# Will this change to a Trainium2 kernel pass its check?

The kernel runs 3 model parts in a row (dino, conformer, roberta) on the 8 cores of one Trainium2 chip. It is written with Tile and Bass and kept as a source tree under src/, which a build step joins into one file. The check builds it, runs it in the instruction-level simulator with the race detector on, and compares the outputs with a reference. The source before the change passes.

## The change

~~~diff
--- a/src/common/norm.py
+++ b/src/common/norm.py
@@ -22,10 +22,8 @@
     sums, minus = (area.tile([P, 2], F32, name=name) for name in ("sums", "minus"))
     for i, (func, scale) in enumerate(((ACTF.Square, n**-0.5), (ACTF.Identity, 1.0 / n))):
         nc.scalar.mul(minus[:, i : i + 1], x[:, 0:1], -scale)
-        last = nc.scalar.activation(
-            junk[:], x[:], func, bias=minus[:, i : i + 1], scale=scale, accum_out=sums[:, i : i + 1]
-        )
-    return sums[:, 0:1], sums[:, 1:2], last
+        nc.scalar.activation(junk[:], x[:], func, bias=minus[:, i : i + 1], scale=scale, accum_out=sums[:, i : i + 1])
+    return sums[:, 0:1], sums[:, 1:2]
 def finish_by_act(nc, area, x, square, mean, eps):
     minus_var, full_mean = column(area, "minus_var", 1), column(area, "full_mean", 1)
     nc.vector.scalar_tensor_tensor(minus_var[:], mean, mean, square, op0=ALU.mult, op1=ALU.subtract)
--- a/src/conformer/mlp_1.py
+++ b/src/conformer/mlp_1.py
@@ -16,8 +16,9 @@
     for i in (2, 1):
         c.blocks[i].load(c.nc.gpsimd, c.ins)
     load_rotary(c, c.nc.gpsimd)
-def own_slot(c):
+def own_slot(c, stored):
     nc = c.nc
+    c.load("w_q", "w_v", behind=stored(), depth=2)
     c.table(ACTF.Sqrt)
     for i in (0, 2):
         turn_block(c, i)
@@ -40,8 +41,7 @@
         turn.read(k, k % 2 == 1)
     yield
     junk = c.area("normed").tile([P, D], BF16, name="junk", tag="xh", bufs=2)
-    *c.by_act, last = moments_by_act(nc, c.area("small"), junk, c.xs[1])
-    c.load("w_f1down", "w_k", "w_q", "w_v", behind=last)
+    c.by_act = moments_by_act(nc, c.area("small"), junk, c.xs[1])
     yield
     c.mlp1 = Mlp(c, "f1", None, c.h1)
     c.own_up = c.mlp1.up_begin(0, c.bank("own_up", [P, 2 * BANK]))
@@ -50,8 +50,8 @@
     yield
 def mlp_1(c, store_last_layer):
     nc, xs = c.nc, c.xs
+    store_last_layer()
     c.load("w_o0")
-    store_last_layer()
     load_free_rows(c, nc.gpsimd)
     open_first_block(c)
     keep_tiles(c)
--- a/src/conformer/plan.py
+++ b/src/conformer/plan.py
@@ -16,7 +16,7 @@
     "conformer.x": Span(92160, 8192, "oproj", "mlp_1"),
     "conformer.probs": Span(92160, 8192, "attend", "attend"),
     "conformer.pick": Span(100352, 4608, "mlp_1", "mlp_2"),
-    "conformer.w_k": Span(104960, 16384, "hand_over", "conv"),
+    "conformer.w_k": Span(104960, 16384, "down", "conv"),
     "conformer.w_q": Span(121344, 16384, "hand_over", "conv"),
     "conformer.w_v": Span(137728, 16384, "hand_over", "conv"),
     "conformer.recv": Span(154112, 8192, "mlp_1", "attend"),
--- a/src/dino/down.py
+++ b/src/dino/down.py
@@ -10,7 +10,7 @@
         steps += [(tiles[i - lag], 0)] if i >= lag else []
     return steps
 ONWARD_TILES = sum(n for _, n in OUT_CHUNKS[:ONWARD_CHUNKS])
-FIRST_STEPS = interleave(range(ONWARD_TILES), 3)
+FIRST_STEPS = interleave(range(ONWARD_TILES), 4)
 LAST_STEPS = interleave(range(ONWARD_TILES, KT), KT - ONWARD_TILES)
 def multiply(k, m, part, acc):
     weight = lambda f: k.weight(f"w_down{f // DR}").at(f % DR)[:, m * P : (m + 1) * P]
@@ -54,7 +54,8 @@
         k, (m0, n) = self.k, OUT_CHUNKS[c]
         cols, here = slice(m0 * P, (m0 + n) * P), slice(0, n * P)
         onward = c < ONWARD_CHUNKS
-        copy(k.nc, False, k.onward.tiles[0][:, cols] if onward else k.rest_rows[:], self.turned[c][:, 0, here])
+        rows = k.onward.tiles[0][:, cols] if onward else k.rest_rows[:]
+        k.rows_stored = copy(k.nc, False, rows, self.turned[c][:, 0, here])
         if onward:
             k.onward.send(cols, "rows_sent")
         copy(k.nc, True, k.extra_rows[:, cols], self.turned[c][0:TE, 1, here])
--- a/src/schedule.py
+++ b/src/schedule.py
@@ -51,9 +51,10 @@
         tc.no_sync_barrier()
         with tc.manual_schedule():
             enter("down")
+            c.load("w_f1down", "w_k", depth=2)
             rest = down(d)
             enter("hand_over")
-            own = own_slot(c)
+            own = own_slot(c, lambda: d.rows_stored)
             for _ in rest:
                 next(own)
             enter("mlp_1")
~~~

## Review

The change moves the loads of w_f1down, w_k, w_q and w_v earlier, shifts the span of conformer.w_k to start at down, and raises a lag from 3 to 4. This read of src/schedule.py is to find out in what order the phases are issued.

~~~text
$ cat -n src/schedule.py | sed -n '1,80p'
1	import contextlib
2	from src.common.arena import Span
3	from src.common.base import ENG
4	from src.common.machine import Machine
5	from src.common.rows import DieTiles, PairRows, RowsOut
6	from src.conformer import plan as conformer_plan
7	from src.conformer.attend import attention as conformer_attention
8	from src.conformer.config import Conformer
9	from src.conformer.conv import convolution
10	from src.conformer.mlp_1 import mlp_1, own_slot
11	from src.conformer.mlp_1 import prepare as prepare_conformer
12	from src.conformer.mlp_2 import mlp_2
13	from src.dino import plan as dino_plan
14	from src.dino.attention import attention as dino_attention
15	from src.dino.config import ONWARD_CHUNKS, Dino
16	from src.dino.down import close_rows, down
17	from src.dino.gate_up import gate_up
18	from src.dino.ln1 import ln1
19	from src.dino.oproj import oproj_and_ln2
20	from src.roberta import plan as roberta_plan
21	from src.roberta.config import Roberta
22	from src.roberta.layers import layers, store
23	from src.roberta.start import prepare as prepare_roberta
24	STAGES = (*dino_plan.STAGES, *conformer_plan.STAGES, *roberta_plan.STAGES)
25	CONSTANTS = {"common.const": Span(0, 2048, STAGES[0], STAGES[-1])}
26	AREAS = {**CONSTANTS, **dino_plan.AREAS, **conformer_plan.AREAS, **roberta_plan.AREAS}
27	BANKS = {**dino_plan.BANKS, **conformer_plan.BANKS}
28	PAIR_PARTS = {"x_low": (0, 512), "x_high": (512, 1024)}
29	FIRST_BURST = 26
30	def run(tc, ins, outs):
31	    with contextlib.ExitStack() as stack:
32	        m = Machine(tc, stack, AREAS, BANKS, STAGES)
33	        d, c, r = (kind(m, ins[kind.name], out) for kind, out in zip((Dino, Conformer, Roberta), outs))
34	        for layer in (d, c, r):
35	            layer.rows_out = RowsOut(m, layer.name, layer.out)
36	        m.stream.add([*dino_plan.weights(d), *conformer_plan.weights(c), *roberta_plan.weights(r)])
37	        all_stages(m, d, c, r)
38	def all_stages(m, d, c, r):
39	    tc, enter = m.tc, m.arena.enter
40	    enter("ln1")
41	    ln1(d)
42	    enter("attention")
43	    dino_attention(d)
44	    with tc.manual_schedule(engines={ENG.PE, ENG.SP}):
45	        with tc.manual_schedule(engines={ENG.Activation, ENG.DVE}):
46	            enter("oproj")
47	            d.onward = DieTiles(m, conformer_plan.input_tiles(c), ONWARD_CHUNKS)
48	            oproj_and_ln2(d)
49	            enter("gate_up")
50	            gate_up(d, lambda: first_of_conformer(m, c))
51	        tc.no_sync_barrier()
52	        with tc.manual_schedule():
53	            enter("down")
54	            rest = down(d)
55	            enter("hand_over")
56	            own = own_slot(c)
57	            for _ in rest:
58	                next(own)
59	            enter("mlp_1")
60	            close_rows(d)
61	            mlp_1(c, d.rows_out.store)
62	            enter("attend")
63	            conformer_attention(c)
64	            enter("conv")
65	            c.rows_out.onward = PairRows(m, roberta_plan.input_tile(r), PAIR_PARTS)
66	            convolution(c)
67	            enter("mlp_2")
68	            mlp_2(c, lambda: first_of_roberta(m, r))
69	            enter("layer_0")
70	            c.rows_out.store()
71	            layers(r)
72	            store(r)
73	            m.exchange.close()
74	def first_of_conformer(m, c):
75	    prepare_conformer(c)
76	    m.stream.depth = 3
77	    c.load("w_f1up")
78	def first_of_roberta(m, r):
79	    prepare_roberta(r)
80	    m.stream.burst(FIRST_BURST)
~~~

The lines show the order: down(d) is called at line 54 and may return a generator, hand_over is entered at 55, own_slot at 56 and mlp_1 at 61. What does src/dino/down.py do before its first yield?

~~~text
$ cat -n src/dino/down.py | sed -n '1,80p'
1	from src.common.base import ALU, BF16, P
2	from src.common.evacuate import copy
3	from src.dino.config import DR, FT, KT, ONWARD_CHUNKS, OUT_CHUNKS, PART_TILES, TE, TL, extra_row
4	from src.dino.params import vec
5	from src.dino.plan import row_tiles
6	def interleave(tiles, lag):
7	    steps = []
8	    for i in range(len(tiles) + lag):
9	        steps += [(tiles[i], 1)] if i < len(tiles) else []
10	        steps += [(tiles[i - lag], 0)] if i >= lag else []
11	    return steps
12	ONWARD_TILES = sum(n for _, n in OUT_CHUNKS[:ONWARD_CHUNKS])
13	FIRST_STEPS = interleave(range(ONWARD_TILES), 3)
14	LAST_STEPS = interleave(range(ONWARD_TILES, KT), KT - ONWARD_TILES)
15	def multiply(k, m, part, acc):
16	    weight = lambda f: k.weight(f"w_down{f // DR}").at(f % DR)[:, m * P : (m + 1) * P]
17	    k.pe.sum(acc, weight, lambda f: k.hid[:, part, f, :], range(FT))
18	def send_part(k, m, acc):
19	    copy(k.nc, True, k.parts[:, m, :], acc)
20	    i, at = divmod(m, PART_TILES)
21	    if at == PART_TILES - 1:
22	        tiles = slice(i * PART_TILES, m + 1)
23	        k.exchange.to_pair(f"part{i}", (k.parts_got[:, tiles, :], k.parts[:, tiles, :]), sent="part_sent")
24	        k.exchange.wait(f"part{i}", [k.parts_got[:, tiles, :]])
25	def finish_tile(k, m, acc):
26	    y, rest, scale = k.area("keep").tile([P, TL], BF16, name="y", bufs=3), k.residual[:, m, :], vec(k, "ls_m", m)
27	    for out, sums in ((rest, k.parts_got[:, m, :]), (y[:], acc)):
28	        k.nc.vector.scalar_tensor_tensor(out=out, in0=sums, scalar=scale, in1=rest, op0=ALU.mult, op1=ALU.add)
29	    return y
30	class Down:
31	    def __init__(self, k):
32	        self.k, self.ready, self.turned = k, [], {}
33	    def step(self, m, part, bank):
34	        acc = self.k.bank(bank)[:, 0:TL]
35	        multiply(self.k, m, part, acc)
36	        if part:
37	            send_part(self.k, m, acc)
38	        self.leave()
39	        if not part:
40	            self.ready.append((m, finish_tile(self.k, m, acc)))
41	    def leave(self):
42	        if not self.ready:
43	            return
44	        (m, y), k = self.ready.pop(), self.k
45	        c, (m0, n) = next((c, chunk) for c, chunk in enumerate(OUT_CHUNKS) if chunk[0] <= m < sum(chunk))
46	        if m == m0:
47	            self.turned[c] = k.bank("turned", [P, 2, 512], BF16)
48	        at = slice((m - m0) * P, (m - m0 + 1) * P)
49	        k.pe.transpose(self.turned[c][:, 0, at], y[:, 0:P])
50	        k.pe.transpose(self.turned[c][0:TE, 1, at], y[:, P:TL])
51	        if m == m0 + n - 1:
52	            self.store(c)
53	    def store(self, c):
54	        k, (m0, n) = self.k, OUT_CHUNKS[c]
55	        cols, here = slice(m0 * P, (m0 + n) * P), slice(0, n * P)
56	        onward = c < ONWARD_CHUNKS
57	        copy(k.nc, False, k.onward.tiles[0][:, cols] if onward else k.rest_rows[:], self.turned[c][:, 0, here])
58	        if onward:
59	            k.onward.send(cols, "rows_sent")
60	        copy(k.nc, True, k.extra_rows[:, cols], self.turned[c][0:TE, 1, here])
61	def send_images(k, extra):
62	    width, own = ONWARD_TILES * P, lambda r: slice(P * r, P * (r + 1))
63	    if not extra:
64	        k.rows_out.send(lambda r: (own(r), slice(0, width)), lambda r: k.onward.tiles[0][:])
65	        return
66	    k.rows_out.send(lambda r: (own(r), slice(width, KT * P)), lambda r: k.rest_rows[:])
67	    k.rows_out.send(lambda r: (slice(extra_row(r), extra_row(r) + TE), slice(0, KT * P)), lambda r: k.extra_rows[:])
68	def down(k):
69	    row_tiles(k)
70	    d = Down(k)
71	    for m, part in FIRST_STEPS:
72	        d.step(m, part, "down")
73	    def rest():
74	        for m, part in LAST_STEPS:
75	            d.step(m, part, "late")
76	            if (m, part) == (KT - 1, 1):
77	                send_images(k, False)
78	            yield
79	        d.leave()
80	        send_images(k, True)
~~~

The order of the stages down, hand_over and mlp_1 is known from src/schedule.py lines 53 to 61. In src/conformer/mlp_1.py, which statements of own_slot run before its first yield, and where do its loads and moments_by_act stand?

~~~text
$ cat -n src/conformer/mlp_1.py | sed -n '1,80p'
1	from src.common.base import ACTF, ALU, BANK, BF16, P
2	from src.common.norm import finish_by_act, moments_by_act
3	from src.conformer.attend import keep_warm
4	from src.conformer.config import D, EPS, NT
5	from src.conformer.mlp import Mlp
6	from src.conformer.params import (
7	    double_rotary, load_free_rows, load_rotary, make_blocks, make_constants, more_taps, turn_block, turn_vectors,
8	)
9	from src.conformer.plan import keep_tiles, open_first_block, token_tiles
10	from src.conformer.residual import count_rows, finish_stats, root, turn_of
11	VECTORS = ("g_f1", "b_f1")
12	def prepare(c):
13	    make_blocks(c)
14	    make_constants(c)
15	    c.blocks[0].load(c.nc.scalar, c.ins)
16	    for i in (2, 1):
17	        c.blocks[i].load(c.nc.gpsimd, c.ins)
18	    load_rotary(c, c.nc.gpsimd)
19	def own_slot(c):
20	    nc = c.nc
21	    c.table(ACTF.Sqrt)
22	    for i in (0, 2):
23	        turn_block(c, i)
24	    c.h1 = token_tiles(c, 1)
25	    yield
26	    st = count_rows(c, c.xs[0])
27	    yield
28	    own_norm = root(c, st)
29	    yield
30	    turn = turn_of(c, c.xs[0], own_norm, VECTORS, c.h1[0])
31	    turn.norm(0, 2)
32	    turn.norm(2, 6)
33	    yield
34	    turn.turn_block(0, 2)
35	    turn.read(0, False)
36	    turn.read(1, True)
37	    yield
38	    turn.turn_block(2, 6)
39	    for k in range(2, NT):
40	        turn.read(k, k % 2 == 1)
41	    yield
42	    junk = c.area("normed").tile([P, D], BF16, name="junk", tag="xh", bufs=2)
43	    *c.by_act, last = moments_by_act(nc, c.area("small"), junk, c.xs[1])
44	    c.load("w_f1down", "w_k", "w_q", "w_v", behind=last)
45	    yield
46	    c.mlp1 = Mlp(c, "f1", None, c.h1)
47	    c.own_up = c.mlp1.up_begin(0, c.bank("own_up", [P, 2 * BANK]))
48	    for k in range(2):
49	        c.own_up[1](k)
50	    yield
51	def mlp_1(c, store_last_layer):
52	    nc, xs = c.nc, c.xs
53	    c.load("w_o0")
54	    store_last_layer()
55	    load_free_rows(c, nc.gpsimd)
56	    open_first_block(c)
57	    keep_tiles(c)
58	    mlp = c.mlp1
59	    mlp.hidden_tiles(c.area("mlp_1"))
60	    turns = {}
61	    def normed(j, norm):
62	        turns[j] = turn_of(c, xs[j], norm, VECTORS, c.h1[j])
63	        turns[j].norm(0, NT)
64	    def turned(j, act=True):
65	        for k in (0, 4):
66	            turns[j].turn_block(k, 4)
67	        for k in range(NT):
68	            turns[j].read(k, act and k >= 4)
69	    (own_dst, own), (next_dst, next_one) = c.own_up, mlp.up_begin(1)
70	    for k in range(2, 6):
71	        own(k)
72	    normed(1, finish_by_act(nc, c.area("small"), xs[1], *c.by_act, c.consts.eps[EPS]))
73	    turned(1)
74	    normed(2, root(c, count_rows(c, xs[2])))
75	    for emit, k in ((own, 6), (own, 7), (next_one, 0), (next_one, 1), (next_one, 2), (next_one, 3)):
76	        emit(k)
77	    counted = count_rows(c, xs[3])
78	    turned(2)
79	    for k in range(4, NT):
80	        next_one(k)
~~~

The lines showed FIRST_STEPS before down returns, and own_slot as a generator whose body starts after one step of rest. conformer.w_k covers bytes 104960 to 121344. Which spans of src/dino/plan.py lie over 104960 to 121344 in the stages gate_up, down and hand_over?

~~~text
$ cat -n src/dino/plan.py | sed -n '1,80p'
1	import concourse.bass as bass
2	from src.common.arena import Banks, Span
3	from src.common.base import BF16, CORES, F32, P
4	from src.common.exchange import Block
5	from src.common.stream import Weight, row_pieces
6	from src.dino.config import (
7	    D, DR, E, FC, FT, G, H, HD, KT, NC, NDR, NFC, NT, ONWARD_CHUNKS, OUT_CHUNKS, PART_TILES, T, TE, TG, TL, VW,
8	    chunk_row,
9	)
10	STAGES = ("ln1", "attention", "oproj", "ln2", "gate_up", "down", "hand_over")
11	AREAS = {
12	    "dino.keep": Span(2048, 8192, "ln1", "hand_over"),
13	    "dino.early": Span(10240, 49152, "ln1", "ln2"),
14	    "dino.last_w": Span(10240, 12288, "gate_up", "hand_over"),
15	    "dino.att": Span(59392, 75104, "ln1", "attention"),
16	    "dino.ln1": Span(134496, 29120, "ln1", "ln1"),
17	    "dino.exps": Span(134496, 12288, "attention", "attention"),
18	    "dino.exact": Span(146784, 16832, "attention", "attention"),
19	    "dino.squares": Span(163616, 6912, "ln1", "ln1"),
20	    "dino.x2": Span(163616, 6912, "attention", "gate_up"),
21	    "dino.exact_more": Span(170528, 5440, "attention", "attention"),
22	    "dino.late": Span(59392, 32768, "oproj", "hand_over"),
23	    "dino.late_w": Span(104960, 49152, "oproj", "gate_up"),
24	    "dino.ln2": Span(154112, 8960, "oproj", "gate_up"),
25	    "dino.rows": Span(154112, 4096, "down", "hand_over"),
26	    "dino.w_o": Span(175968, 36864, "ln1", "oproj"),
27	    "dino.down_w": Span(175968, 36864, "ln2", "hand_over"),
28	}
29	W_SLOT = KT * FC * 2
30	MLP_BANKS = {f"b{i}": Banks(i) for i in range(8)}
31	BANKS = {
32	    "ln1": {
33	        **{f"turned{i}": Banks(i) for i in range(2)},
34	        **{name: Banks(2 + 2 * i, places=2) for i, name in enumerate(("q01", "k01", "qk2"))},
35	    },
36	    "attention": {"score0": Banks(0, 2), "score1": Banks(2, 2), "acc": Banks(4, 3), "side": Banks(7)},
37	    **dict.fromkeys(("oproj", "ln2", "gate_up"), MLP_BANKS),
38	    "down": {"down": Banks(2, places=5), "turned": Banks(0, places=2)},
39	    "hand_over": {
40	        "turned": Banks(0, places=2), "late": Banks(2, places=2), "one": Banks(4, places=2), "own_up": Banks(6, 2),
41	    },
42	}
43	RING = 6
44	UB = 4
45	FIRST_BLOCK = Block(*(f"chunk{c}" for c in range(NC)), "mixA", "mixB")
46	SECOND_BLOCK = Block(
47	    *(f"h2_{g}" for g in range(G)), *(f"part{i}" for i in range(KT // PART_TILES)), "part_sent", "rows", "rows_sent",
48	)
49	def keep_tiles(k):
50	    area = k.area("keep")
51	    k.gotA = area.tile([P, 8, TL], BF16, name="gotA")
52	    k.gotB = area.tile([P, 8, TL], BF16, name="gotB")
53	    k.bias_qkv = area.tile([P, 5], F32, name="bias_qkv")
54	def attention_tiles(k):
55	    area = k.area("att")
56	    k.h = area.tile([P, NT, KT, P], BF16, name="h")
57	    half = k.h[:, NC - 1, :, :].rearrange("p (two j) n -> p two (j n)", two=2)
58	    half = [half[:, i, :].rearrange("p (j n) -> p j n", n=E) for i in range(2)]
59	    k.h_own = [k.h[:, c, :, :] for c in range(NC - 1)] + [half[0]]
60	    k.h_peer = [k.h[:, NC + c, :, :] for c in range(NC - 1)] + [half[1]]
61	    k.exchange.open(FIRST_BLOCK, [k.h, k.gotA, k.gotB])
62	    k.w_qkv = area.tile([P, KT, 3 * HD], BF16, name="w_qkv")
63	    k.q01, k.k01, k.qk2, k.kq2 = (area.tile([P, T], BF16, name=n) for n in ("q01", "k01", "qk2", "kq2"))
64	    k.v = area.tile([P, NT, H, VW], BF16, name="v")
65	    k.mix = area.tile([P, NT, H, E], BF16, name="mix")
66	    k.mixA = area.tile([P, T], BF16, name="mixA")
67	    k.mixB = area.tile([E, T], BF16, name="mixB")
68	    k.inv = area.tile([P, 2 * NT], F32, name="inv")
69	    k.mix_exact = area.tile([P, H * NT, E], BF16, name="mix_exact")
70	    k.nc.gpsimd.memset(k.mix_exact[:], 0.0)
71	    k.nc.gpsimd.memset(k.v[:, :, :, E:VW], 1.0)
72	    area = k.area("ln1")
73	    k.xt = [area.tile([P, D], BF16, name=f"xt{c}") for c in range(NC)]
74	    k.ln1_row = area.tile([1, 2, D], BF16, name="ln1_row")
75	    k.bias_row = area.tile([1, 3, HD], BF16, name="bias_row")
76	def score_tiles(k):
77	    k.exp_ring = [k.area("exps").tile([P, 2, UB * P], BF16, name=f"exp{i}") for i in range(RING)]
78	    k.score_ps = [k.bank(f"score{i}", [P, 2, 512]) for i in range(2)]
79	    k.acc_ps, k.side_ps = k.bank("acc", [P, 3, 512]), k.bank("side")
80	    k.x2 = k.area("x2").tile([P, KT, TL], F32, name="x2")
~~~

dino.late_w covers 104960 to 154112 from oproj to gate_up; conformer.w_k now takes the first 16384 of these bytes at down. How does src/common/arena.py end one span and accept the next tenant after it?

~~~text
$ cat -n src/common/arena.py | sed -n '1,80p'
1	from typing import NamedTuple
2	from src.common.base import BYTES, F32
3	SBUF_BYTES = 212832
4	ALIGN = 32
5	BANK_BYTES = 2048
6	N_BANKS = 8
7	class Span(NamedTuple):
8	    at: int
9	    size: int
10	    first: str
11	    last: str
12	class Banks(NamedTuple):
13	    first: int
14	    width: int = 1
15	    places: int = 1
16	def size_of(shape, dtype):
17	    n = BYTES[dtype]
18	    for s in shape[1:]:
19	        n *= s
20	    return -(-n // ALIGN) * ALIGN
21	def check_plan(spans, banks, when):
22	    for stage, plan in banks.items():
23	        taken = [b for first, width, places in plan.values() for b in range(first, first + width * places)]
24	        if len(taken) > len(set(taken)) or max(taken, default=0) >= N_BANKS:
25	            raise ValueError(f"stage {stage} has too many PSUM banks, or uses one twice")
26	    seen = []
27	    for name, (at, size, first, last) in spans.items():
28	        if at % ALIGN or at < 0 or at + size > SBUF_BYTES or when[first] > when[last]:
29	            raise ValueError(f"area {name} is misplaced")
30	        for other, lo, hi, a, b in seen:
31	            if at < hi and lo < at + size and when[first] <= b and a <= when[last]:
32	                raise ValueError(f"areas {name} and {other} share bytes in one stage")
33	        seen.append((name, at, at + size, when[first], when[last]))
34	class Area:
35	    def __init__(self, arena, name):
36	        self.arena, self.name = arena, name
37	        self.at, self.size, self.first, self.last = arena.plan[name]
38	        self.used, self.places = 0, {}
39	    def tile(self, shape, dtype, name, tag=None, bufs=1):
40	        n, tag = size_of(shape, dtype), tag or name
41	        if tag not in self.places:
42	            self.places[tag] = (self.room(n * bufs)[1], n, bufs)
43	        byte, size, bufs = self.places[tag]
44	        if n > size or (bufs > 1 and n < size):
45	            raise ValueError(f"{name} has another size than the first tile {tag}")
46	        return self.place(shape, dtype, name, byte, **({} if bufs == 1 else {"tag": f"{self.name}.{tag}", "bufs": bufs}))
47	    def room(self, size, byte=None):
48	        if byte is None:
49	            byte, self.used = self.used, self.used + size
50	        if byte + size > self.size:
51	            raise ValueError(f"area {self.name} has no room for {size} bytes at {byte}")
52	        return self, byte
53	    def place(self, shape, dtype, name, byte=0, **how):
54	        self.room(size_of(shape, dtype) * how.get("bufs", 1), byte)
55	        self.arena.check_stage(self)
56	        return self.arena.sbuf.tile(shape, dtype, name=name, offset=self.at + byte, **how)
57	class FreeBanks:
58	    def __init__(self, pool):
59	        self.pool, self.free, self.held = pool, list(range(N_BANKS)), {}
60	    def take(self, shape, dtype=F32, n=1):
61	        starts = [b for b in self.free if n == 1 or (b % 2 == 0 and b + 1 in self.free)]
62	        first = min(starts, key=lambda b: max(self.free.index(b + i) for i in range(n)))
63	        for i in range(n):
64	            self.free.remove(first + i)
65	        t = bank_tile(self.pool, shape, dtype, f"b{first}", first, n)
66	        self.held[id(t)] = (t, range(first, first + n))
67	        return t
68	    def release(self, t):
69	        self.free.extend(self.held.pop(id(t))[1])
70	    def order(self):
71	        ((_, (held,)),) = self.held.values()
72	        self.free.sort(key=lambda b: (b // 2 != held // 2, b))
73	def bank_tile(pool, shape, dtype, name, first, width, **how):
74	    if size_of(shape, dtype) > width * BANK_BYTES or first + width > N_BANKS:
75	        raise ValueError(f"{name} does not fit into its PSUM banks")
76	    return pool.tile(shape, dtype, name=name, offset=first * BANK_BYTES, **how)
77	class Arena:
78	    def __init__(self, tc, stack, spans, banks, stages):
79	        self.stages = {s: i for i, s in enumerate(stages)}
80	        check_plan(spans, banks, self.stages)
~~~

src/common/arena.py line 32 rejects areas that share bytes in one stage; with late_w ended at gate_up the new span raises no such error, and tiles pass to a pool at a fixed offset. Which other lines of src/ call moments_by_act or name rows_stored, and which use nc.sync?

~~~text
$ grep -rnE 'moments_by_act|rows_stored|def to_pair|def send|def store|nc\.sync|by_act|\.hold\(|stream\.held|rows_sent|part_sent' src
src/dino/params.py:25:def store_ln1_params(k, bank):
src/dino/down.py:18:def send_part(k, m, acc):
src/dino/down.py:23:        k.exchange.to_pair(f"part{i}", (k.parts_got[:, tiles, :], k.parts[:, tiles, :]), sent="part_sent")
src/dino/down.py:53:    def store(self, c):
src/dino/down.py:59:            k.onward.send(cols, "rows_sent")
src/dino/down.py:61:def send_images(k, extra):
src/dino/down.py:83:    k.exchange.sent("part_sent", [k.parts])
src/dino/down.py:85:    k.exchange.sent("rows_sent", [k.onward.tiles[0], k.rest_rows, k.extra_rows])
src/dino/side_jobs.py:48:        def store():
src/dino/project.py:28:    def store(self):
src/dino/project.py:49:    def store(self):
src/dino/plan.py:47:    *(f"h2_{g}" for g in range(G)), *(f"part{i}" for i in range(KT // PART_TILES)), "part_sent", "rows", "rows_sent",
src/dino/attention.py:49:    def store():
src/dino/ln1.py:22:        load = k.nc.sync.dma_start(out=k.xt[c][0:n], in_=k.ins["x"][first : first + n, :])
src/dino/ln1.py:54:    def store_a(self):
src/dino/ln1.py:56:    def store_b(self, on_act=False):
src/dino/ln1.py:58:    def send(self):
src/common/norm.py:20:def moments_by_act(nc, area, junk, x):
src/common/norm.py:29:def finish_by_act(nc, area, x, square, mean, eps):
src/common/stream.py:60:                self.nc.sync.dma_start(out=dst, in_=src).then_inc(sem, 16)
src/common/rows.py:9:    def send(self, block_of, src_of, sem="rows", **how):
src/common/rows.py:14:        self.m.exchange.send(plan, "rows_sent", **how)
src/common/rows.py:17:    def store(self, view=None):
src/common/rows.py:20:            self.stores.add(self.m.nc.sync.dma_start(out=view(self.out), in_=view(self.image)))
src/common/rows.py:25:    def send(self, cols, sent):
src/common/machine.py:19:        self.sync_rank = self.nc.sync.partition_id()
src/common/vectors.py:26:    def store(self, nc, bank):
src/common/exchange.py:33:    def send(self, plan, sent=None, half=False, sources=None):
src/common/exchange.py:65:    def to_pair(self, name, *copies, **how):
src/roberta/layers.py:95:def store(k):
src/roberta/norm.py:5:def send_sums(k, site, X, ch, u, last=False):
src/roberta/plan.py:32:    *("rows%d%d" % key for key in GATHERS), "rows_sent",
src/conformer/mlp_1.py:2:from src.common.norm import finish_by_act, moments_by_act
src/conformer/mlp_1.py:43:    *c.by_act, last = moments_by_act(nc, c.area("small"), junk, c.xs[1])
src/conformer/mlp_1.py:72:    normed(1, finish_by_act(nc, c.area("small"), xs[1], *c.by_act, c.consts.eps[EPS]))
src/conformer/mlp.py:105:                c.stream.hold(c.pe.last)
src/conformer/project.py:28:def send_queries(c, src):
src/conformer/mlp_2.py:14:    c.stream.hold(mlp.silu(0, dst))
src/conformer/mlp_2.py:46:    c.exchange.sent("rows_sent", [rows])
src/conformer/plan.py:38:    *(f"halo{g}" for g in range(len(HALO_TILES))), "sent", "rows", "rows_sent",
(43 lines in all)
~~~

moments_by_act has one caller, src/conformer/mlp_1.py line 43; the sync queue carries stream loads (src/common/stream.py 60), the loads of src/dino/ln1.py 22 and the store of src/common/rows.py 20; rows_stored is absent before the change. How does src/common/rows.py issue that store, and how does it send?

~~~text
$ cat -n src/common/rows.py | sed -n '1,60p'
1	from src.common.base import BF16, ENG
2	from src.common.order import Disjoint
3	from src.common.routes import arms_of
4	class RowsOut:
5	    def __init__(self, m, name, out, onward=None):
6	        self.m, self.out, self.onward = m, out, onward
7	        self.image = m.nc.dram_tensor(f"{name}_rows", list(out.shape), BF16)
8	        self.stores = Disjoint(m.tc, "disjoint parts of the output")
9	    def send(self, block_of, src_of, sem="rows", **how):
10	        def plan(rank):
11	            (rows, cols), src = block_of(rank), src_of(rank)
12	            onward = self.onward.transfers(rank, rows, cols, src) if self.onward else []
13	            return [*onward, (0, self.image[rows, cols], src, sem)]
14	        self.m.exchange.send(plan, "rows_sent", **how)
15	    def arrived(self, sem="rows", part=None):
16	        self.m.exchange.wait(sem, [self.image if part is None else part])
17	    def store(self, view=None):
18	        view = view or (lambda t: t[:, :])
19	        for _ in arms_of(self.m.tc, 0, ENG.SP):
20	            self.stores.add(self.m.nc.sync.dma_start(out=view(self.out), in_=view(self.image)))
21	class DieTiles:
22	    def __init__(self, m, tiles, times):
23	        self.m, self.tiles, self.times, self.sent = m, tiles, times, 0
24	        self.sems = [f"x{j}" for j in range(1, len(tiles))]
25	    def send(self, cols, sent):
26	        self.sent += 1
27	        plan = lambda r: [(r ^ j, t[:, cols], self.tiles[0][:, cols], f"x{j}") for j, t in enumerate(self.tiles) if j]
28	        self.m.exchange.send(plan, sent)
29	        if self.sent == self.times:
30	            for j, sem in enumerate(self.sems, 1):
31	                self.m.exchange.wait(sem, [self.tiles[j]])
32	class PairRows:
33	    def __init__(self, m, tile, parts):
34	        self.m, self.tile, self.parts = m, tile, parts
35	    def shared(self):
36	        return [self.tile]
37	    def transfers(self, rank, rows, cols, src):
38	        sem = next(s for s, (a, b) in self.parts.items() if a <= cols.start and cols.stop <= b)
39	        return [(to, self.tile[:, rank % 2, cols], src, sem) for to in (rank ^ 1, rank)]
40	    def arrived(self, cols):
41	        for sem, (a, b) in self.parts.items():
42	            if b == cols.stop:
43	                self.m.exchange.wait(sem, [self.tile[:, :, a:b]])
~~~

The store of src/common/rows.py line 20 goes on the sync queue, and sends go through the exchange. Which lines of docs/ explain tile release and tiles placed by offset?

~~~text
$ grep -rnE 'done=|tile_critical|released|offset=' docs
(library or docs, not printed)
~~~

On the other side stand the readers of the bytes that conformer.w_k takes earlier: does src/dino/gate_up.py finish its reads before it returns?

~~~text
$ cat -n src/dino/gate_up.py | sed -n '1,80p'
1	from src.common.base import ACTF, ALU, F32, P, spread_inner
2	from src.dino.config import FPC, FT, G, KT, SPLIT, TG, TL
3	from src.dino.params import vec
4	RESIDUAL_TILES = {10: slice(0, 6), 12: slice(6, KT)}
5	def gate_up_matmuls(k, f, sets, accs, fresh=(True, True)):
6	    cols = slice((f % FPC) * P, (f % FPC + 1) * P)
7	    step = sets[1] - sets[0] if len(sets) > 1 else 1
8	    tokens = lambda j: k.h2all[:, sets[0] : sets[-1] + 1 : step, j, :]
9	    for acc, which, new in zip(accs, ("w_gate", "w_up"), fresh):
10	        w = k.weight(f"{which}{f // FPC}")
11	        k.pe.sum(acc, lambda j: w.at(j)[:, cols], tokens, range(KT), start=new, skip_group_check=True)
12	def gate_up_store(k, f, sets, accs):
13	    nc = k.nc
14	    gate, up = accs
15	    n = len(sets) * TG
16	    act = k.area("ln2").tile([P, 2 * TL], F32, name="act", bufs=3)
17	    nc.scalar.activation(act[:, 0:n], gate, ACTF.Silu, bias=vec(k, "b_gate", f))
18	    at = 0
19	    for side in (0, 1):
20	        mine = [s for s in sets if s // G == side]
21	        if mine:
22	            g0, m = mine[0] % G, len(mine) * TG
23	            nc.vector.scalar_tensor_tensor(
24	                out=k.hid[:, side, f, g0 * TG : g0 * TG + m],
25	                in0=up[:, at : at + m],
26	                scalar=vec(k, "b_up", f),
27	                in1=act[:, at : at + m],
28	                op0=ALU.add,
29	                op1=ALU.mult,
30	            )
31	            at += m
32	def gate_up_tile(k, f, sets, banks):
33	    n = len(sets) * TG
34	    if len(banks) == 1:
35	        accs, fresh = (banks[0][:, 0:n], banks[0][:, n : 2 * n]), (True, False)
36	    else:
37	        accs, fresh = [b[:, 0:n] for b in banks], (True, True)
38	    gate_up_matmuls(k, f, sets, accs, fresh)
39	    gate_up_store(k, f, sets, accs)
40	def make_residual(k, tiles):
41	    nc, n = k.nc, tiles.stop - tiles.start
42	    shift = k.bo_ls[:, tiles]
43	    nc.vector.tensor_mul(shift, vec(k, "b_down", tiles.start, n), vec(k, "ls_m", tiles.start, n))
44	    nc.vector.tensor_tensor(out=k.residual[:, tiles], in0=k.x2[:, tiles], in1=spread_inner(shift, TL), op=ALU.add)
45	def gate_up(k, prefetch):
46	    for f in range(SPLIT, FT):
47	        i = 2 * (f % 4)
48	        gate_up_tile(k, f, [0, 1, 2, 3], [k.bank(f"b{b}") for b in (i, i + 1)])
49	        if f in RESIDUAL_TILES:
50	            make_residual(k, RESIDUAL_TILES[f])
51	        if f == SPLIT:
52	            k.load("w_down3")
53	            prefetch()
~~~

gate_up in src/dino/gate_up.py lines 46 to 53 emits each of its reads before it returns, so before the new loads. The search pointed to 02-tile.md line 48 for tiles placed by offset. What must the first write of a tile wait for when its bytes overlap earlier tiles?

~~~text
$ cat -n docs/trainium-docs/programming-models/02-tile.md | sed -n '46,66p'
(library or docs, not printed)
~~~

By line 48 of 02-tile.md, the first write of a tile placed with offset= waits for the last use of the tiles written before it on the same bytes. The end of down decides what the output store waits for. What do rest and close_rows in src/dino/down.py wait for before store_last_layer puts the image on the sync queue?

~~~text
$ cat -n src/dino/down.py | sed -n '68,95p'
68	def down(k):
69	    row_tiles(k)
70	    d = Down(k)
71	    for m, part in FIRST_STEPS:
72	        d.step(m, part, "down")
73	    def rest():
74	        for m, part in LAST_STEPS:
75	            d.step(m, part, "late")
76	            if (m, part) == (KT - 1, 1):
77	                send_images(k, False)
78	            yield
79	        d.leave()
80	        send_images(k, True)
81	    return rest()
82	def close_rows(k):
83	    k.exchange.sent("part_sent", [k.parts])
84	    k.rows_out.arrived()
85	    k.exchange.sent("rows_sent", [k.onward.tiles[0], k.rest_rows, k.extra_rows])
~~~

The rows are sent by src/dino/down.py 77 and 80 and awaited at 84. Which lines of src/ name w_gate, w_up or dino weights through gate_up_matmuls, gate_up_tile or gate_up_store, so could read after down begins?

~~~text
$ grep -rnE 'gate_up_matmuls|gate_up_tile|gate_up_store|"w_gate|"w_up|late_w|w_gate' src
src/dino/config.py:55:        "w_gate": (None, "hbm"),
src/dino/config.py:56:        "w_up": (None, "hbm"),
src/dino/plan.py:23:    "dino.late_w": Span(104960, 49152, "oproj", "gate_up"),
src/dino/plan.py:133:    rooms = k.arena.rooms(W_SLOT, "dino.early", "dino.late_w", "dino.down_w", "dino.last_w")
src/dino/plan.py:134:    pairs = [gate_up(k, rooms, c, which) for c in range(NFC) for which in ("w_gate", "w_up")]
src/dino/ln1.py:194:    k.load("w_gate0", "w_up0", "w_gate1", depth=lambda i: 3 if i + n < 16 else 5)
src/dino/ln1.py:195:    k.load("w_up1", pieces=EARLY_PIECES, depth=5)
src/dino/gate_up.py:5:def gate_up_matmuls(k, f, sets, accs, fresh=(True, True)):
src/dino/gate_up.py:9:    for acc, which, new in zip(accs, ("w_gate", "w_up"), fresh):
src/dino/gate_up.py:12:def gate_up_store(k, f, sets, accs):
src/dino/gate_up.py:32:def gate_up_tile(k, f, sets, banks):
src/dino/gate_up.py:38:    gate_up_matmuls(k, f, sets, accs, fresh)
src/dino/gate_up.py:39:    gate_up_store(k, f, sets, accs)
src/dino/gate_up.py:48:        gate_up_tile(k, f, [0, 1, 2, 3], [k.bank(f"b{b}") for b in (i, i + 1)])
src/dino/oproj.py:5:from src.dino.gate_up import gate_up_matmuls, gate_up_store, gate_up_tile
src/dino/oproj.py:63:    k.load("w_up1", behind=k.got_all, depth=2)
src/dino/oproj.py:79:    k.load("w_gate2", "w_up2", "w_gate3", "w_up3", behind=k.ln2_done, depth=lambda i: (1, 3, 4, 4)[i // PIECES])
src/dino/oproj.py:92:        gate_up_matmuls(k, f, [0], accs, (f % 3 == 0, False))
src/dino/oproj.py:97:        gate_up_store(k, f, [0], accs)
src/dino/oproj.py:99:        gate_up_tile(k, f, sets, [bank((1, 2, 3, 4, 5, 6, 7)[i % 7])])
src/roberta/config.py:51:        "w_up": (None, None, "hbm"),
src/roberta/plan.py:59:            add(f"w_up{layer}_{s}", [P, 1, F], row_pieces(rows("w_up")[2 * P * s : 2 * P * (s + 1), :], 1), 2)
src/roberta/plan.py:68:    return k.weight(f"w_up{layer}_{kk // 2}").at(kk % 2)[:, P * c : P * (c + 1)]
src/roberta/ffn.py:51:        reads = [*(t for s in range(4) for t in k.weight(f"w_up{self.layer}_{s}").tiles), k.y_T]
src/conformer/plan.py:79:        rows_of(c, "w_f1up", "w_up", 1),
src/conformer/plan.py:89:        rows_of(c, "w_f2up", "w_up", 1),
~~~

The grep named src/dino/gate_up.py and src/dino/oproj.py as the readers of dino's w_gate and w_up; oproj_and_ln2 and gate_up are called before down at src/schedule.py 48 and 50, so no such read was seen after the new loads. Left unread: lines of oproj.py between those printed. Does the changed kernel pass the check?

## Verdict

1. The change loads w_f1down and w_k at down, w_q and w_v behind rows_stored, w_o0 behind the output store, and sets the lag to 4.
2. Bytes: w_k (104960 to 121344) overlaps dino.late_w, which ends at gate_up, so arena.py 31 accepts it. gate_up.py 46-53 emits the reads before schedule.py 53; 02-tile.md line 48 makes the first write wait for them. w_q keeps its stage, because own_slot runs after hand_over is entered at schedule.py 55 and before mlp_1 is entered.
3. rows_stored: down.py 51-58 stores the last onward chunk in the first step of rest, before own_slot runs. It is emitted earlier, so the load behind it closes no cycle.
4. Lag: y holds at most one pending tile. Each down bank's reader is emitted before its next writer.
5. Sync queue, the heaviest risk: w_o0 now waits behind the store of rank 0. The rows are sent by down.py 77 and 80 and awaited at 84, all before mlp_1, so what w_o0 waits for behind the store is likely all emitted before it. Not read: the consumer of w_o0.
6. moments_by_act has one caller, updated with it. Passes.

Forecast: passes.

## The check

~~~text
tile_stack_dino_conformer_roberta.py: 49 modules, 3501 lines
Relative error of output 0 in the simulator: 3.047e-03
Relative error of output 1 in the simulator: 4.761e-03
Relative error of output 2 in the simulator: 7.085e-03
1 passed
~~~

## What the pass rests on

The kernel passed, which leaves open why. The change puts w_k on the bytes of w_gate2 and w_up2 earlier, so the wait on their matmuls weighs most. Which lines of docs/ say whether declare_no_dep also lifts the wait of a tile placed by offset?

~~~text
$ grep -rnE declare_no_dep docs
(library or docs, not printed)
~~~

Line 327 of 02-tile.md says that declare_no_dep on a tile's write can drop other waits as well, so it isolates nothing. Another break reads w_gate2 after w_k is loaded. Which lines of the page tell what happens to a tile used after a later tile took its bytes?

~~~text
$ grep -rnE 'last use|Deadlock detected|waiting for tile|manual_schedule|traced order|used after' docs/trainium-docs/programming-models/02-tile.md
(library or docs, not printed)
~~~

Line 206 of 02-tile.md says that, in a manual_schedule region, the written order has to be runnable, and the compile ends where work waits for a slot of a pool which nothing but work written further down on its own engine gives back; a late read of w_gate2 by another engine would likely just hold sync. The lag of FIRST_STEPS is left: does a lag of 0 let finish_tile read parts_got before its part is awaited?

The lag puts step (m, 0) behind the step that sends and awaits the part with tile m. PART_TILES is 2, so part 0 is sent and awaited at (1, 1); send_part emits that wait at src/dino/down.py line 24 or so, and finish_tile reads parts_got. With lag 0, (0, 0) comes before (1, 1): vector reads parts_got of tile 0 with no arrival ordered before it. The read should find bytes that no part has written, likely those of an earlier tenant such as k.h.

~~~diff
--- a/src/dino/down.py
+++ b/src/dino/down.py
@@ -10,7 +10,7 @@
         steps += [(tiles[i - lag], 0)] if i >= lag else []
     return steps
 ONWARD_TILES = sum(n for _, n in OUT_CHUNKS[:ONWARD_CHUNKS])
-FIRST_STEPS = interleave(range(ONWARD_TILES), 4)
+FIRST_STEPS = interleave(range(ONWARD_TILES), 0)
 LAST_STEPS = interleave(range(ONWARD_TILES, KT), KT - ONWARD_TILES)
 def multiply(k, m, part, acc):
     weight = lambda f: k.weight(f"w_down{f // DR}").at(f % DR)[:, m * P : (m + 1) * P]
~~~

Bad read: the build should accept the kernel, and the simulator should stop at the scalar_tensor_tensor of finish_tile because parts_got of tile 0 is uninitialized or last written through another tensor; less likely a RaceCondition with the remote write.

~~~text
tile_stack_dino_conformer_roberta.py: 49 modules, 3501 lines
E   concourse.bass_interp.WorkerFailure: Worker process crashed during simulation: 1 (exit code 1), 2 (exit code 1), 3 (exit code 1), 4 (exit code 1), 5 (exit code 1), 6 (exit code 1), 7 (exit code 1), 8 (exit code 1)
E   Worker 1 raised RuntimeError: Attempt to read data for sbuf tensor parts_got_3322 (id: 128) accessed memory that's potentially conflicting with
E     - h_108 (debug: Some(OpDebugInfo(OpDebugInfoData { op_name: None, tensorizer_id: None, filename: Some("tile_stack_dino_conformer_roberta.py"), lineno: Some(83), bass_funcname: Some("common_arena__Area.place"), kernel_name: Some("test_tile_stack_dino_conformer_roberta:timed_kernel"), 
E    [len(self.mem_ids) = 767]
E   caused by RuntimeError: in instruction I-5146: OpDebugInfo(OpDebugInfoData { op_name: None, tensorizer_id: None, filename: Some("tile_stack_dino_conformer_roberta.py"), lineno: Some(2302), bass_funcname: Some("dino_down__finish_tile"), kernel_name: Some("test_tile_stack_dino_conformer_roberta:timed_kernel"), 
E   (The other workers' errors are in this exception's `raised`, and on stderr.)
1 failed
~~~

## Why

With lag 4, FIRST_STEPS in src/dino/down.py still emits (1, 1) before (0, 0): send_part sends part0 and emits the wait for it on parts_got, and finish_tile's read of parts_got for tile 0 is written after that. The changed kernel passed; with the lag alone set to 0, worker 1 stopped in finish_tile, because its read of parts_got met bytes potentially conflicting with h. This bears out the lag's part in the pass. The runs do not isolate the earlier loads of w_f1down and w_k, the loads of w_q and w_v behind rows_stored, or the moved output store. In these runs, lags 3 and 4, which emit the wait for part0 ahead of the finish of tile 0, held, and lag 0, which emits that finish first, failed.

Read before the verdict: src/schedule.py:1-80, src/dino/down.py:1-80, src/conformer/mlp_1.py:1-80, src/dino/plan.py:1-80, src/common/arena.py:1-80, src/common/rows.py:1-60, src/dino/gate_up.py:1-80, docs/trainium-docs/programming-models/02-tile.md:46-66, src/dino/down.py:68-95.
